# Will this change to a Trainium2 kernel pass its check?

The kernel runs 3 model parts in a row (tinyllama, hgrn, minicpm2) on the 8 cores of one Trainium2 chip. It is written with Tile and Bass and kept as a source tree under src/, which a build step joins into one file. The check builds it, runs it in the instruction-level simulator with the race detector on, and compares the outputs with a reference. The source before the change passes.

## The change

~~~diff
--- a/src/minicpm2/plan.py
+++ b/src/minicpm2/plan.py
@@ -5,14 +5,14 @@
 ROW = PAST + 1
 QKV = G * 2 * E + 2 * E + E
 PLAN = [
-    Buf("m_v_sb", (P, B, POS_TILES * E), BF16, "h_close", "m_attend"),
+    Buf("m_v_sb", (P, B, POS_TILES * E), BF16, "m_qkv", "m_attend"),
     Buf("m_kT", (P, PAIRS, ROW), BF16, "t_mix", "m_attend"),
     Buf("m_w_once", (P, KT, (G + 2) * E), BF16, "h_ffn", "h_ffn1"),
     Buf("m_w_qkv", (P, KT, QKV), BF16, "h_ffn1", "m_qkv"),
     Buf("m_w_o", (E, G, D), BF16, "h_ffn", "m_mix"),
-    *weights.bufs("m_w_gate", KT, HID, 1, "h_mix", "m_ffn"),
-    *weights.bufs("m_w_up", KT, HID, 1, "h_mix", "m_ffn"),
-    Buf("m_w_down", (P, HID_TILES, D), BF16, "h_close", "m_ffn"),
+    *weights.bufs("m_w_gate", KT, HID, 1, "m_qkv", "m_ffn"),
+    *weights.bufs("m_w_up", KT, HID, 1, "m_qkv", "m_ffn"),
+    Buf("m_w_down", (P, HID_TILES, D), BF16, "m_qkv", "m_ffn"),
     Buf("m_rot", (P, P), BF16, "start", "m_qkv"),
     Buf("m_pick", (P, E), BF16, "start", "m_mix"),
     Buf("m_spread", (B, HEADS), BF16, "start", "m_attend"),
--- a/src/schedule.py
+++ b/src/schedule.py
@@ -99,7 +99,7 @@
     h_enter.send_sums(kit, 1)
     mark, send_mix = project(kit, 1)
     send_mix()
-    push(m_ffn.loads(kit) + m_qkv.loads(kit) + m_oproj.loads(kit), after=mark)
+    push(m_qkv.loads(kit) + m_oproj.loads(kit), after=mark)
     for c in range(COUNT):
         h_oproj.run(kit, c)
     behind, ahead = (h_ffn.gate_up(kit, c) for c in range(COUNT))
@@ -124,7 +124,7 @@
     outputs.store_kept(kit, 0, kit.outs[0])
     tok = done.turn(1, kit.kept["h_y"][1])
     mark = m_qkv.run(kit)
-    kit.stream.push(m_cache.value_loads(kit) + m_ffn.down_loads(kit), after=mark)
+    kit.stream.push(m_cache.value_loads(kit) + m_ffn.loads(kit) + m_ffn.down_loads(kit), after=mark)
     done.store(1, tok, kit.outs[1], after=mark)
     m_attention.scores(kit)
     m_attention.mix(kit)
~~~

## Review

The diff moves four tiles (the value tile m_v_sb and three weight tiles) in src/minicpm2/plan.py from phases h_close and h_mix to a start at m_qkv, and moves the pushes of m_ffn.loads in src/schedule.py. This read around both hunks is to find out in which order the phases, marks and pushes stand in src/schedule.py.

~~~text
$ cat -n src/schedule.py | sed -n '60,139p'
60	    push(vectors(kit) + m_cache.key_loads(kit) + loads[:4])
61	    t_attention.start(kit)
62	    t_attention.scores(kit, 2)
63	    t_attention.scores(kit, 1)
64	    t_attention.mix(kit, 2)
65	    t_attention.scores(kit, 0)
66	    t_attention.mix(kit, 1)
67	    t_oproj.send(kit, 1)
68	    t_attention.mix(kit, 0)
69	    t_oproj.send(kit, 0)
70	    kit.vectors.finish()
71	    h_project.biases(kit)
72	    m_setup.matrices(kit)
73	    evac = Evac(kit.nc)
74	    m_cache.turn_keys(kit, evac, range(0, 6))
75	    for c in range(COUNT):
76	        t_oproj.run(kit, c)
77	    m_cache.turn_keys(kit, evac, range(6, 12))
78	    wave = t_ffn.gate_up(kit, 0).wave_steps(4)
79	    mark = wave[0]()
80	    push(loads[4:] + t_ffn.down_loads(kit) + h_project.loads(kit) + h_oproj.loads(kit) + h_ffn.loads(kit), after=mark)
81	    steps.run(wave[1:])
82	    t_ffn.down(kit, 0)
83	def second_layer(kit):
84	    push = kit.stream.push
85	    wave = t_ffn.gate_up(kit, 1).wave_steps(4)
86	    steps.run(wave[:1])
87	    h_enter.fold_gain(kit)
88	    steps.run(wave[1:3])
89	    t_ffn.close(kit, 0)
90	    h_enter.send(kit, 0)
91	    steps.run(wave[3:])
92	    push(h_ffn.down_loads(kit))
93	    h_enter.send_sums(kit, 0)
94	    t_ffn.down(kit, 1)
95	    send_mix = project(kit, 0)[1]
96	    t_ffn.close(kit, 1)
97	    h_enter.send(kit, 1)
98	    send_mix()
99	    h_enter.send_sums(kit, 1)
100	    mark, send_mix = project(kit, 1)
101	    send_mix()
102	    push(m_ffn.loads(kit) + m_qkv.loads(kit) + m_oproj.loads(kit), after=mark)
103	    for c in range(COUNT):
104	        h_oproj.run(kit, c)
105	    behind, ahead = (h_ffn.gate_up(kit, c) for c in range(COUNT))
106	    steps.run(behind.steps()[:2])
107	    m_setup.blanks(kit)
108	    steps.run(ahead.steps())
109	    steps.run(behind.steps()[2:])
110	    with kit.tc.issue_after(behind.made.ins):
111	        m_qkv.double(kit)
112	    rest = h_ffn.down(kit, 0).steps()
113	    steps.run(h_ffn.down(kit, 1).steps())
114	    m_qkv.enter(kit)
115	    return rest
116	def project(kit, c):
117	    groups = h_project.steps(kit, c)
118	    first = groups[0]()
119	    kept = outputs.keep(kit, c, kit.kept["h_in"][c][0])
120	    steps.run(groups[1:])
121	    return first, lambda: h_oproj.send(kit, c, after=kept)
122	def third_layer(kit, rest):
123	    done = Outputs(kit)
124	    outputs.store_kept(kit, 0, kit.outs[0])
125	    tok = done.turn(1, kit.kept["h_y"][1])
126	    mark = m_qkv.run(kit)
127	    kit.stream.push(m_cache.value_loads(kit) + m_ffn.down_loads(kit), after=mark)
128	    done.store(1, tok, kit.outs[1], after=mark)
129	    m_attention.scores(kit)
130	    m_attention.mix(kit)
131	    m_oproj.run(kit, meanwhile=lambda: steps.run(rest))
132	    m_ffn.run(kit, meanwhile=lambda: last_stores(kit, done))
133	    m_close.run(kit)
134	def last_stores(kit, done):
135	    done.store(0, done.turn(0, kit.kept["h_y"][0]), kit.outs[1])
136	    outputs.store_kept(kit, 1, kit.outs[0])
~~~

src/schedule.py showed the order: m_qkv.run at line 126, pushes at 127, while the list rest from h_ffn.down(kit, 0) runs at line 131 inside m_oproj.run, after the new pushes. Following Buf in the src/minicpm2/plan.py hunk, this grep is to find which tiles are planned, with what phases, and where Buf and the phase list are defined.

~~~text
$ grep -rnE 'Buf\(|weights\.bufs|class Buf|def bufs|h_close|PHASES' src
src/minicpm2/plan.py:8:    Buf("m_v_sb", (P, B, POS_TILES * E), BF16, "h_close", "m_attend"),
src/minicpm2/plan.py:9:    Buf("m_kT", (P, PAIRS, ROW), BF16, "t_mix", "m_attend"),
src/minicpm2/plan.py:10:    Buf("m_w_once", (P, KT, (G + 2) * E), BF16, "h_ffn", "h_ffn1"),
src/minicpm2/plan.py:11:    Buf("m_w_qkv", (P, KT, QKV), BF16, "h_ffn1", "m_qkv"),
src/minicpm2/plan.py:12:    Buf("m_w_o", (E, G, D), BF16, "h_ffn", "m_mix"),
src/minicpm2/plan.py:13:    *weights.bufs("m_w_gate", KT, HID, 1, "h_mix", "m_ffn"),
src/minicpm2/plan.py:14:    *weights.bufs("m_w_up", KT, HID, 1, "h_mix", "m_ffn"),
src/minicpm2/plan.py:15:    Buf("m_w_down", (P, HID_TILES, D), BF16, "h_close", "m_ffn"),
src/minicpm2/plan.py:16:    Buf("m_rot", (P, P), BF16, "start", "m_qkv"),
src/minicpm2/plan.py:17:    Buf("m_pick", (P, E), BF16, "start", "m_mix"),
src/minicpm2/plan.py:18:    Buf("m_spread", (B, HEADS), BF16, "start", "m_attend"),
src/minicpm2/plan.py:19:    Buf("m_qb", (P, (PAIRS + 1) * HEADS), BF16, "h_ffn1", "m_attend"),
src/minicpm2/plan.py:20:    Buf("m_x_own", (P, 2, B), BF16, "h_close", "m_qkv"),
src/minicpm2/plan.py:21:    Buf("m_sq", (P, KT, B), BF16, "m_qkv", "m_ffn"),
src/minicpm2/plan.py:22:    Buf("m_xg", (P, KT, B), BF16, "m_qkv", "m_qkv"),
src/minicpm2/plan.py:23:    Buf("m_rstd_col", (B, 1), F32, "m_qkv", "m_qkv"),
src/minicpm2/plan.py:24:    Buf("m_rstd_split", (B, 2, 1), BF16, "m_qkv", "m_qkv"),
src/minicpm2/plan.py:25:    Buf("m_rstd", (P, B), F32, "m_qkv", "m_qkv"),
src/minicpm2/plan.py:26:    Buf("m_raw", (P, G + 1, B), BF16, "m_qkv", "m_qkv"),
src/minicpm2/plan.py:27:    Buf("m_v_new", (B, 2, E), BF16, "m_qkv", "m_attend"),
src/minicpm2/plan.py:28:    Buf("m_v_rep", (HEADS, P), BF16, "m_qkv", "m_attend"),
src/minicpm2/plan.py:29:    Buf("m_p", (HEADS, ROW), BF16, "m_attend", "m_attend"),
src/minicpm2/plan.py:30:    Buf("m_top", (HEADS, 1), F32, "m_attend", "m_attend"),
src/minicpm2/plan.py:31:    Buf("m_sum", (HEADS, 1), F32, "m_attend", "m_attend"),
src/minicpm2/plan.py:32:    Buf("m_pT", (P, POS_TILES + 3, HEADS), BF16, "m_attend", "m_attend"),
src/minicpm2/plan.py:33:    Buf("m_diag", (HEADS, 2, HEADS), BF16, "h_ffn1", "m_attend"),
src/minicpm2/plan.py:34:    Buf("m_halves", (P, HEADS), BF16, "m_attend", "m_mix"),
src/minicpm2/plan.py:35:    Buf("m_mix", (E, B, G), BF16, "m_mix", "m_mix"),
src/minicpm2/plan.py:36:    Buf("m_part", (P, KT, B), BF16, "m_mix", "m_ffn"),
src/minicpm2/plan.py:37:    Buf("m_x1", (P, KT, B), F32, "m_mix", "m_close"),
src/minicpm2/plan.py:38:    Buf("m_gx", (P, KT, B), BF16, "m_ffn", "m_ffn"),
src/minicpm2/plan.py:39:    Buf("m_sq2", (P, KT, B), BF16, "m_ffn", "m_ffn"),
src/minicpm2/plan.py:40:    Buf("m_rstd2", (B, 1), F32, "m_ffn", "m_ffn"),
src/minicpm2/plan.py:41:    Buf("m_rstd2_split", (B, 2, 1), BF16, "m_ffn", "m_ffn"),
src/minicpm2/plan.py:42:    Buf("m_rstd_t", (P, B), F32, "m_ffn", "m_ffn"),
src/minicpm2/plan.py:43:    Buf("m_both", (P, 2, HID_TILES, B), F32, "m_ffn", "m_ffn"),
src/minicpm2/plan.py:44:    Buf("m_act", (P, HID_TILES, B), F32, "m_ffn", "m_ffn"),
src/minicpm2/plan.py:45:    Buf("m_hid", (P, HID_TILES, B), BF16, "m_ffn", "m_ffn"),
src/minicpm2/plan.py:46:    Buf("m_last", (P, KT, B), BF16, "m_ffn", "m_close"),
src/minicpm2/plan.py:47:    Buf("m_y", (P, KT, B), BF16, "m_close", "end"),
(94 lines in all)
~~~

The list gave minicpm2 tiles with phases but was cut at 40 lines, so the definition of Buf and the neighbours were not shown. Line 131 of schedule.py runs rest of h_ffn.down inside m_oproj.run; this grep, on names from the diff and the h_ffn calls, is to find which hgrn tiles and phase ends stand in the hgrn tree.

~~~text
$ grep -rnE 'Buf\(|weights\.bufs|h_w_down|h_w_gate' src/hgrn
src/hgrn/plan.py:8:    *weights.bufs("h_w_yuf", KT, 3 * CH + PAD, 1, "t_attend", "h_mix"),
src/hgrn/plan.py:9:    Buf("h_w_o", (CT, 2 * CORES, OWN), BF16, "t_attend", "h_ffn"),
src/hgrn/plan.py:10:    *weights.bufs("h_w_gate", KT, HID, 1, "t_attend", "h_ffn1"),
src/hgrn/plan.py:11:    *weights.bufs("h_w_up", KT, HID, 1, "t_attend", "h_ffn1"),
src/hgrn/plan.py:12:    *weights.bufs("h_w_down", CORES * len(HID_TILES), OWN, 1, "t_wave3", "h_close"),
src/hgrn/plan.py:13:    Buf("h_half_bias", (CT, 2), F32, "start", "h_mix"),
src/hgrn/plan.py:18:    *[Buf(f"h_{name}{m}", (CT, 3 if name == "pre" else 1, WIDEST), F32, "h_project", "h_mix") for m in range(2) for name in SCRATCH],
src/hgrn/ffn.py:10:    tile = kit.take("h_w_down.0")
src/hgrn/ffn.py:11:    kit.kept["h_w_down"] = Weights(kit, "h_w_down", CORES * len(HID_TILES), 1, [tile])
src/hgrn/ffn.py:24:    return glu.Down(kit, box(kit, c), kit.kept["h_w_down"], HID_TILES, kit.kept["h_x1"][c][:], y[:])
~~~

The cut list of planned tiles did not show where Buf and its phases are defined. Following Buf and PLAN from src/minicpm2/plan.py, this grep is to find the code that turns a phase pair into an address, and the code that orders the reuse of that address.

~~~text
$ grep -rnE 'Buf =|class |def |"m_qkv"|"h_mix"|after' src/common
src/common/kit.py:8:class Kit:
src/common/kit.py:21:    def start(self):
src/common/kit.py:26:    def find_core(self):
src/common/kit.py:28:    def take(self, name):
src/common/kit.py:30:    def bank(self, ring, shape, **kw):
src/common/kit.py:32:    def own(self, width):
src/common/kit.py:34:    def own_clipped(self, width, total):
src/common/kit.py:36:    def glu_work(self, t):
src/common/outputs.py:9:def keep(kit, c, y_all):
src/common/outputs.py:12:def store_kept(kit, c, out):
src/common/outputs.py:23:class Outputs:
src/common/outputs.py:24:    def __init__(self, kit):
src/common/outputs.py:26:    def turn(self, c, y):
src/common/outputs.py:35:    def store(self, c, tok, out, after=None):
src/common/outputs.py:39:            self.kit.line.gather(got, tok[:, i, :], "R p f -> S p R f", after)
src/common/arena.py:10:class Buf:
src/common/arena.py:17:    def bytes(self):
src/common/arena.py:22:    def meets(self, other):
src/common/arena.py:24:def each(name, shape, dtype, born, dies):
src/common/arena.py:26:def split_col(name, born, dies):
src/common/arena.py:29:def fit(order):
src/common/arena.py:41:def pack(bufs, rounds=600):
src/common/arena.py:58:class Arena:
src/common/arena.py:59:    def __init__(self, pool, bufs):
src/common/arena.py:62:    def take(self, name):
src/common/arena.py:65:    def again(self, name):
src/common/arena.py:68:    def take_chunks(self, name, count):
src/common/banks.py:4:class Banks:
src/common/banks.py:5:    def __init__(self, pool):
src/common/banks.py:7:    def take(self, ring, shape, dtype=mybir.dt.float32):
src/common/stream.py:6:class Load:
src/common/stream.py:9:class Stream:
src/common/stream.py:10:    def __init__(self, tc):
src/common/stream.py:13:    def push(self, loads, after=None):
src/common/stream.py:20:            if after is not None:
src/common/stream.py:21:                self.tc.add_manual_dep(section, after.ins.name, SYNC, reason="leave the DMA engines to the exchange")
src/common/stream.py:22:def strips(out, src, count):
src/common/stream.py:26:def whole(tile, src, count=1):
src/common/evac.py:1:class Evac:
src/common/evac.py:2:    def __init__(self, nc, pattern="va"):
(124 lines in all)
~~~

The greps showed that Buf is at line 10 of src/common/arena.py, with meets at 22 and pack at 41, and h_w_down.0 lasts from t_wave3 to h_close. This read, from Buf in the diff, is to find how overlapping lifetimes become addresses and whether pack can fail or is fixed by PLAN alone.

~~~text
$ cat -n src/common/arena.py | sed -n '1,76p'
1	from dataclasses import dataclass
2	from concourse import mybir
3	from src.common.chunks import BLOCK, COUNT, H, fill
4	from src.common.epochs import INDEX
5	ALIGN = 64
6	LIMIT = 212_736
7	SMALL = 1024
8	SEED = 7
9	@dataclass(frozen=True)
10	class Buf:
11	    name: str
12	    shape: tuple
13	    dtype: object
14	    born: str
15	    dies: str
16	    @property
17	    def bytes(self):
18	        n = mybir.dt.size(self.dtype)
19	        for extent in self.shape[1:]:
20	            n *= extent
21	        return -(-n // ALIGN) * ALIGN
22	    def meets(self, other):
23	        return INDEX[self.born] <= INDEX[other.dies] and INDEX[other.born] <= INDEX[self.dies]
24	def each(name, shape, dtype, born, dies):
25	    return [Buf(f"{name}{c}", fill(shape, c), dtype, born, dies) for c in range(COUNT)]
26	def split_col(name, born, dies):
27	    out = each(name, (BLOCK, H), mybir.dt.float32, born, dies)
28	    return out + [Buf(f"{name}{c}_split", fill((BLOCK, 2, H), c), mybir.dt.bfloat16, born, dies) for c in range(COUNT)]
29	def fit(order):
30	    at, top, placed = {}, 0, []
31	    for b in order:
32	        spot = 0
33	        for lo, hi in sorted((at[p.name], at[p.name] + p.bytes) for p in placed if p.meets(b)):
34	            if spot + b.bytes <= lo:
35	                break
36	            spot = max(spot, hi)
37	        at[b.name] = spot
38	        top = max(top, spot + b.bytes)
39	        placed.append(b)
40	    return at, top
41	def pack(bufs, rounds=600):
42	    order = sorted(bufs, key=lambda b: (b.bytes < SMALL, INDEX[b.born] - INDEX[b.dies], -b.bytes))
43	    large = sum(b.bytes >= SMALL for b in bufs)
44	    at, top = fit(order)
45	    seed = SEED
46	    for _ in range(rounds):
47	        if top <= LIMIT:
48	            break
49	        seed = (seed * 1103515245 + 12345) % 2**31
50	        i, j = seed // 7 % large, seed // 7919 % large
51	        trial = list(order)
52	        trial.insert(j, trial.pop(i))
53	        found = fit(trial)
54	        if found[1] <= top:
55	            order, (at, top) = trial, found
56	    assert top <= LIMIT, f"the plan needs {top} bytes a partition"
57	    return at
58	class Arena:
59	    def __init__(self, pool, bufs):
60	        self.pool, self.bufs, self.at = pool, {b.name: b for b in bufs}, pack(bufs)
61	        assert len(self.bufs) == len(bufs), "two buffers of one name"
62	    def take(self, name):
63	        b = self.bufs.pop(name)
64	        return self.pool.tile(list(b.shape), b.dtype, name=name, offset=self.at[name])
65	    def again(self, name):
66	        b = self.bufs[name]
67	        return self.pool.tile(list(b.shape), b.dtype, name=name, offset=self.at[name])
68	    def take_chunks(self, name, count):
69	        return [self.take(f"{name}{i}") for i in range(count)]
~~~

arena.py lines 22-23 and 29-57 showed that two tiles may share bytes when their phase intervals do not meet, and that pack works from the sizes, order, births and deaths of the planned tiles. INDEX comes from src/common/epochs.py per line 4. This read is to find how h_close and m_qkv stand in that order.

~~~text
$ cat -n src/common/epochs.py | sed -n '1,40p'
1	ORDER = (
2	    "start",
3	    "t_qkv",
4	    "t_attend",
5	    "t_mix",
6	    "t_ffn",
7	    "t_wave0",
8	    "t_wave1",
9	    "t_wave2",
10	    "t_wave3",
11	    "h_project",
12	    "h_mix",
13	    "h_ffn",
14	    "h_ffn1",
15	    "h_close",
16	    "m_qkv",
17	    "m_attend",
18	    "m_mix",
19	    "m_ffn",
20	    "m_close",
21	    "end",
22	)
23	INDEX = {name: i for i, name in enumerate(ORDER)}
~~~

In the src/hgrn grep, h_w_down was planned until h_close at line 12 of src/hgrn/plan.py, and its user is line 24 of src/hgrn/ffn.py. The list rest at schedule.py line 112 comes from that call. This read is to find which tiles the deferred h_ffn.down(kit, 0) touches.

~~~text
$ cat -n src/hgrn/ffn.py | sed -n '1,40p'
1	from src.common import glu, norms
2	from src.common.stream import Load
3	from src.common.types import CORES, P
4	from src.common.weights import Weights, rows, zipped
5	from src.hgrn.config import D, HID_TILES, KT, OWN, OWNERS
6	def loads(kit):
7	    kit.kept["h_w_gu"] = pair = [Weights(kit, f"h_w_{name}", KT, 1) for name in ("gate", "up")]
8	    return zipped(*[w.loads((0, rows(kit.ins[f"hgrn_w_m{name}"]))) for w, name in zip(pair, ("gate", "up"))])
9	def down_loads(kit):
10	    tile = kit.take("h_w_down.0")
11	    kit.kept["h_w_down"] = Weights(kit, "h_w_down", CORES * len(HID_TILES), 1, [tile])
12	    return [Load(tile, ((tile[:], rows(kit.ins["hgrn_w_mdown"][:, kit.own_clipped(OWN, D)])),))]
13	def gate_up(kit, c):
14	    gx_all, ss_all = kit.kept["h_feed"][c]
15	    rstd, hid = kit.take(f"h_rstd{c}"), kit.take(f"h_hid{c}")
16	    factors = norms.Factors(kit, ss_all[0:OWNERS], f"h_rstd_col{c}", rstd, D)
17	    feed = [(k, gx_all[:, k // 2, k % 2, :]) for k in range(KT)]
18	    return glu.GateUp(kit, feed, kit.kept["h_w_gu"], HID_TILES, factors, hid, box(kit, c))
19	def box(kit, c):
20	    return kit.boxes.hidden(c)
21	def down(kit, c):
22	    y = kit.take(f"h_y{c}")
23	    kit.kept.setdefault("h_y", []).append(y)
24	    return glu.Down(kit, box(kit, c), kit.kept["h_w_down"], HID_TILES, kit.kept["h_x1"][c][:], y[:])
~~~

epochs.py puts h_close (line 15) directly before m_qkv (line 16), and ffn.py line 24 gives rest h_w_down, box, h_x1 and h_y. Hazard named: a tile born at m_qkv may now lie on h_w_down, which dies at h_close. This read of src/hgrn/plan.py is to find the deaths of h_x1, h_hid and h_y.

~~~text
$ cat -n src/hgrn/plan.py | sed -n '1,50p'
1	from src.common import weights
2	from src.common.arena import Buf, each, split_col
3	from src.common.chunks import T, WIDEST
4	from src.common.types import BF16, CORES, F32, P
5	from src.hgrn.config import CH, CT, D, HID, HID_TILES, KT, OWN, PAD
6	SCRATCH = ("pre", "keep", "lose")
7	PLAN = [
8	    *weights.bufs("h_w_yuf", KT, 3 * CH + PAD, 1, "t_attend", "h_mix"),
9	    Buf("h_w_o", (CT, 2 * CORES, OWN), BF16, "t_attend", "h_ffn"),
10	    *weights.bufs("h_w_gate", KT, HID, 1, "t_attend", "h_ffn1"),
11	    *weights.bufs("h_w_up", KT, HID, 1, "t_attend", "h_ffn1"),
12	    *weights.bufs("h_w_down", CORES * len(HID_TILES), OWN, 1, "t_wave3", "h_close"),
13	    Buf("h_half_bias", (CT, 2), F32, "start", "h_mix"),
14	    *each("h_sq0", (P, 2, T), BF16, "t_wave0", "h_mix"),
15	    *each("h_ss0", (1, 2, T), BF16, "t_wave0", "h_mix"),
16	    *split_col("h_rstd0_col", "h_project", "h_mix"),
17	    *each("h_rstd0", (P, T), F32, "h_project", "h_mix"),
18	    *[Buf(f"h_{name}{m}", (CT, 3 if name == "pre" else 1, WIDEST), F32, "h_project", "h_mix") for m in range(2) for name in SCRATCH],
19	    *[b for m in range(2) for b in each(f"h_trail{m}_", (CT, 1, T), F32, "h_project", "h_mix")],
20	    *each("h_mixT", (CT, 2, T), BF16, "h_project", "h_mix"),
21	    *each("h_x1", (P, 2, T), F32, "h_mix", "h_close"),
22	    *each("h_sq", (P, 2, T), BF16, "h_mix", "h_ffn"),
23	    *each("h_gx", (P, 2, T), BF16, "h_mix", "h_ffn1"),
24	    *each("h_ss", (1, 2, T), BF16, "h_mix", "h_ffn1"),
25	    *split_col("h_rstd_col", "h_ffn", "h_ffn1"),
26	    *each("h_rstd", (P, T), F32, "h_ffn", "h_ffn1"),
27	    *each("h_hid", (P, len(HID_TILES), T), BF16, "h_ffn", "h_close"),
28	    *each("h_y", (P, 2, T), BF16, "h_ffn", "m_close"),
29	]
~~~

Lines 12 and 21 of src/hgrn/plan.py let h_w_down and h_x1 die at h_close although rest may read them at schedule.py line 131. Following glu.Down from ffn.py line 24, this grep is to find what steps of Down does with its tiles, each at which line.

~~~text
$ grep -rnE '^class |^    def |^        (def|return|for|yield)|matmul|weights|\bw\b|self\.(x|res|add|out|down|box)' src/common/glu.py
2:from src.common.matmul import accumulate
4:class GateUp:
5:    def __init__(self, kit, feed, weights, tiles, factors, hid, box=None):
6:        self.kit, self.feed, self.weights, self.tiles, self.factors, self.hid = kit, feed, weights, tiles, factors, hid
7:        self.box = box
9:    def steps(self):
10:        return [lambda i=i: self.tile(i) for i in range(len(self.tiles))]
11:    def wave_steps(self, parts):
12:        return [*[lambda n=n: self.wave(n, parts) for n in range(parts)], self.settle]
13:    def wave(self, n, parts):
20:        for ps, first in zip(self.banks, self.tiles):
22:                for half, w in enumerate(self.weights):
24:                    done.append(nc.tensor.matmul(ps[:, half, :], w.at(k, first, P), x, start=at == half == 0, stop=last, skip_group_check=True))
27:        return done[0]
28:    def settle(self):
30:        for i, ps in enumerate(self.banks):
35:    def tile(self, i):
40:        for half, w in enumerate(self.weights):
41:            done = accumulate(nc, ps[:, half, :], [(w.at(k, lo, P), x) for k, x in self.feed])
45:        return done
46:    def send(self):
49:            self.kit.line.gather(self.box[:, :, i : i + 2, :], self.hid[:, i : i + 2, :])
50:    def halves(self, i, ps):
55:        def join():
57:            if self.box is not None and i % 2:
60:        return join
63:    def group(s):
65:        return [(lambda bank, j=j: bank[:, j, :], [(w_down.at(i, col, P), hid[:, i, :]) for i in tiles]) for j, col in enumerate(cols)]
72:        nc.tensor.matmul(ps[:].rearrange("p j t -> p (j t)"), kit.consts.ident[:], got[:, r].rearrange("p j t -> p (j t)"), start=r == 0, stop=r == got.shape[1] - 1)
74:class Down:
75:    def __init__(self, kit, box, w_down, tiles, x1, out):
76:        self.kit, self.box, self.w, self.tiles, self.x1, self.out = kit, box, w_down, tiles, x1, out
78:    def steps(self):
80:        return [*[lambda i=i: self.pair(i) for i in pairs], self.leave]
81:    def pair(self, first):
82:        nc, t, last = self.kit.nc, self.out.shape[-1], len(self.tiles)
85:        for r in range(self.box.shape[1]):
88:                    begin, end = first == r == i == j == 0, r == self.box.shape[1] - 1 and i == last - 1
89:                    lhsT = self.w.at(r * last + i, j * P, P)
90:                    done = nc.tensor.matmul(self.ps[:, j, :], lhsT, self.box[:, r, i, :], start=begin, stop=end, skip_group_check=True)
(42 lines in all)
~~~

The result showed glu.py lines 81-90 reading self.w, that is h_w_down, in matmuls on nc.tensor, once the lambdas that steps() returns are called. arena.py line 64 places tiles with pool.tile and offset. This grep in docs is to find what Tile does when a tile is taken over bytes whose old tile is still read later.

~~~text
$ grep -rnE 'offset=|overlap|stale|released? |older tile|after release|deadlock' docs
(library or docs, not printed)
~~~

Line 167 of docs/SKILL.md mentions pool.tile with offset, but the printed part did not give its waits. That leaves the reuse of h_w_down bytes open. This grep in lib/concourse, on offset in pool.tile, is to find how an overlapping older tile is released or ordered.

~~~text
$ grep -rnE '(offset.*(tile|overlap|releas|wait)|(overlap|releas).*(earlier|older|later|new|next) tile|deadlock|after (it|its) (is|was)? ?releas|releases? (the|every|each|any).*tile)' lib/concourse/tile.py
(library or docs, not printed)
~~~

The rule for offset tiles was not shown and stays open. With h_w_down and m_v_sb at lines 12 and 8 of their plans, this grep is to find the extents and the t_ weights that decide whether pack overlaps them.

~~~text
$ grep -rnE '^(HID|D|E|B|G|OWN|KT|PAST|CT|CH|PAD|HID_TILES|POS_TILES|PAIRS|CORES|T|P)\b[^(]*=|(bufs|Buf)\("t_[wkv]' src
src/minicpm2/config.py:2:B = 24
src/minicpm2/config.py:3:PAIRS = 12
src/minicpm2/config.py:4:D = 1536
src/minicpm2/config.py:5:KT = 12
src/minicpm2/config.py:6:G = 3
src/minicpm2/config.py:7:E = 64
src/minicpm2/config.py:8:PAST = 640
src/minicpm2/config.py:9:POS_TILES = 5
src/minicpm2/config.py:11:HID = 480
src/minicpm2/config.py:12:HID_TILES = 4
src/common/chunks.py:8:T, H = "t", "h"
src/common/boxes.py:4:HID_TILES = 4
src/common/types.py:5:P = 128
src/common/types.py:6:CORES = 8
src/common/types.py:8:PAIRS = ("core_a", "core_b")
src/tinyllama/config.py:2:D = 2048
src/tinyllama/config.py:3:KT = 16
src/tinyllama/config.py:5:E = 64
src/tinyllama/config.py:6:HID = 704
src/tinyllama/config.py:7:OWN = 256
src/tinyllama/config.py:8:HID_TILES = (0, 128, 256, 384, 512, HID - 128)
src/tinyllama/plan.py:15:    Buf("t_w_q", (P, KT, HEADS * E), BF16, "start", "t_qkv"),
src/tinyllama/plan.py:17:    Buf("t_w_kk", (P, KT, 2 * E), BF16, "start", "t_qkv"),
src/tinyllama/plan.py:25:    Buf("t_v", (P, TILES, E), BF16, "t_qkv", "t_attend"),
src/tinyllama/plan.py:30:    *weights.bufs("t_w_o", KT, OWN, 1, "start", "t_mix"),
src/tinyllama/plan.py:39:    *weights.bufs("t_w_down", len(HID_TILES), D, len(HID_TILES), "start", "h_project"),
src/hgrn/config.py:2:D = 1536
src/hgrn/config.py:3:KT = 12
src/hgrn/config.py:5:OWN = 256
src/hgrn/config.py:6:CH = 192
src/hgrn/config.py:7:CT = 96
src/hgrn/config.py:8:PAD = 128 - CT
src/hgrn/config.py:9:HID = 512
src/hgrn/config.py:10:HID_TILES = (0, 128, 256, 384)
~~~

The grep gave extents: m_v_sb is 24*5*64*2 = 15360 bytes and h_w_down is 8*4*256*2 = 16384 bytes a partition. It did not show the widths behind T or the complete tinyllama plan, so the offsets stay open, as does Tile's rule for a tile taken over bytes that are still to be read. Does the changed kernel stop on a wait of m_v_sb for h_w_down?

## Verdict

1. The change moves the birth of m_v_sb and m_w_down from h_close, and of m_w_gate and m_w_up from h_mix, to m_qkv. The m_ffn loads move to the push at schedule.py line 127.
2. h_w_down and h_x1 die at h_close (hgrn/plan.py lines 12 and 21). Buf.meets (arena.py lines 22-23) counts equal phases as meeting, so before the change these four tiles could not share their bytes. epochs.py lines 15-16 put m_qkv after h_close, so now they may.
3. The planned death is too early: rest (schedule.py line 112) holds h_ffn.down(kit, 0) and runs inside m_oproj.run at line 131. glu.py lines 89-90 then read h_w_down on nc.tensor; Down also holds h_x1 (ffn.py line 24).
4. Risk that weighs most: m_v_sb on h_w_down. Its load would likely wait for rest, while attention (lines 129-130), which likely reads m_v_sb, stands before rest: a cycle.
5. A gate, up or down tile on h_w_down or h_x1 likely only delays its load, because m_ffn.run (line 132) follows rest and the value loads lead the push.
6. Open are the offsets: the first order of pack (arena.py line 42) puts long spans first among tiles of 1024 bytes or more, so there the shortened tiles come after h_w_down, but the widths behind T and the complete tinyllama plan were not read. Tile's rule for overlapping offsets was not read either; without a wait for later reads the result would be a bad read. The cycle is weighed as likelier.

Forecast: deadlock.

## The check

~~~text
tile_stack_tinyllama_hgrn_minicpm2.py: 47 modules, 1579 lines
E   concourse.bass_interp.DeadlockException: Deadlock detected!
E   Tile m_v_sb_2713 (needed by I-3433, InstRemoteWaitInc from src/common/stream.py:17) is waiting for a slot of tag 'offset=158016 bytes=15360 bufs=1 align_bytes=32' of pool 'arena' (bufs=1); live tiles on the bytes of that tag's free slots: h_w_down.0_1666.
E   Tile m_w_gate.0_2714 (needed by I-3438, InstRemoteWaitInc from src/common/stream.py:17) is waiting for a slot of tag 'offset=116800 bytes=11520 bufs=1 align_bytes=32' of pool 'arena' (bufs=1); live tiles on the bytes of that tag's free slots: h_x10_2098.
E   If tiles on the same bytes must be live at the same time, give one of them other bytes, for example with offset= or a larger ring window.
Core 0 deadlocked waiting for tile slot m_v_sb_2713 (space=SB, bytes=1966080, tag=Some("offset=158016 bytes=15360 bufs=1 align_bytes=32_arena_95")) in I-3433
Core 0 deadlocked waiting for tile slot m_w_gate.0_2714 (space=SB, bytes=1474560, tag=Some("offset=116800 bytes=11520 bufs=1 align_bytes=32_arena_95")) in I-3438
(cores stuck: [0]; every core's waits and its program are in check.log)
1 failed
~~~

## Finding the cause

The build's message answered yes: m_v_sb waits for h_w_down.0 and m_w_gate.0 waits for h_x10, both live. The cure depends on when rest is over, so this grep, from m_oproj.run at schedule.py line 131, is to find where meanwhile is called and which tiles m_oproj takes around it.

~~~text
$ grep -rnE 'def |take|meanwhile|gather|matmul|wait' src/minicpm2/oproj.py
1:from src.common.matmul import accumulate
5:def loads(kit):
6:    kit.kept["m_w_o"] = w = kit.take("m_w_o")
8:def run(kit, meanwhile):
10:    w, mix, part, got = kit.kept.pop("m_w_o"), kit.take("m_mix"), kit.take("m_part"), kit.boxes.next(0, B, KT)
12:    nc.tensor.matmul(one[:], kit.kept["m_mats"][1][:], kit.kept["m_halves"][:], start=True, stop=True)
18:    kit.line.gather(got, part[:])
19:    meanwhile()
20:    kit.kept["m_x1"] = x1 = kit.take("m_x1")
22:def add_parts(kit, got, x, out):
~~~

The build's message named h_w_down.0 and h_x10 as the live tiles that block the loads. This grep of check.log is to find whether its output names further waiting instructions or live tiles, so that the patch gives room to each tile that the deferred rest still reads.

~~~text
$ grep -rnE 'live tiles|waiting for|h_w_down|h_x1|h_hid|m_v_sb' check.log
2:Core 0, ins I-3434, InstNoOp from src/common/stream.py:17 deadlocked waiting for instruction I-3433, InstRemoteWaitInc from src/common/stream.py:17 to start in instruction I-3434
3:Core 0, ins I-2719, BassTileCriticalSection from src/common/stream.py:17 deadlocked waiting for instruction I-3433, InstRemoteWaitInc from src/common/stream.py:17 to start in instruction I-2719
4:Core 0, ins I-2719, BassTileCriticalSection from src/common/stream.py:17 deadlocked waiting for instruction I-3434, InstNoOp from src/common/stream.py:17 to start in instruction I-2719
5:Core 0, ins I-2721, InstRemoteWaitInc from src/common/stream.py:17 deadlocked waiting for instruction I-3433, InstRemoteWaitInc from src/common/stream.py:17 to complete in instruction I-2721
6:Core 0, ins I-2721, InstRemoteWaitInc from src/common/stream.py:17 deadlocked waiting for instruction I-2719, BassTileCriticalSection from src/common/stream.py:17 to start in instruction I-2721
7:Core 0, ins I-3435, InstNoOp from src/common/stream.py:17 deadlocked waiting for instruction I-2719, BassTileCriticalSection from src/common/stream.py:17 to start in instruction I-3435
8:Core 0, ins I-3436, InstRemoteWaitInc from src/common/stream.py:17 deadlocked waiting for instruction I-2721, InstRemoteWaitInc from src/common/stream.py:17 to complete in instruction I-3436
9:Core 0, ins I-3436, InstRemoteWaitInc from src/common/stream.py:17 deadlocked waiting for instruction I-3435, InstNoOp from src/common/stream.py:17 to start in instruction I-3436
10:Core 0, ins I-3439, InstNoOp from src/common/stream.py:17 deadlocked waiting for instruction I-3438, InstRemoteWaitInc from src/common/stream.py:17 to start in instruction I-3439
11:Core 0, ins I-3439, InstNoOp from src/common/stream.py:17 deadlocked waiting for instruction I-3435, InstNoOp from src/common/stream.py:17 to start in instruction I-3439
12:Core 0, ins I-2723, BassTileCriticalSection from src/common/stream.py:17 deadlocked waiting for instruction I-3439, InstNoOp from src/common/stream.py:17 to start in instruction I-2723
13:Core 0, ins I-2723, BassTileCriticalSection from src/common/stream.py:17 deadlocked waiting for instruction I-3438, InstRemoteWaitInc from src/common/stream.py:17 to start in instruction I-2723
14:Core 0, ins I-2725, InstRemoteWaitInc from src/common/stream.py:17 deadlocked waiting for instruction I-3438, InstRemoteWaitInc from src/common/stream.py:17 to complete in instruction I-2725
15:Core 0, ins I-2725, InstRemoteWaitInc from src/common/stream.py:17 deadlocked waiting for instruction I-2723, BassTileCriticalSection from src/common/stream.py:17 to start in instruction I-2725
16:Core 0, ins I-3440, InstNoOp from src/common/stream.py:17 deadlocked waiting for instruction I-2723, BassTileCriticalSection from src/common/stream.py:17 to start in instruction I-3440
[cut]
~~~

rest at schedule.py line 112 reads the box of ffn.py line 24, kept by kit.boxes.hidden. This grep is to find the readers of h_w_down, h_x1 and h_hid and where the boxes lie in memory.

~~~text
$ grep -rnE 'h_x1|h_hid|h_w_down|"h_close"|def hidden|Arena\(|m_v_sb' src
src/minicpm2/plan.py:8:    Buf("m_v_sb", (P, B, POS_TILES * E), BF16, "m_qkv", "m_attend"),
src/minicpm2/plan.py:20:    Buf("m_x_own", (P, 2, B), BF16, "h_close", "m_qkv"),
src/minicpm2/attention.py:26:    values = kit.kept["m_v_sb"][:].rearrange("p b n -> p (b n)")
src/minicpm2/cache.py:13:    kit.kept["m_v_sb"] = tile = kit.take("m_v_sb")
src/schedule.py:35:        arena = Arena(sbuf, plan)
src/common/outputs.py:7:    Buf("y_all", (BLOCK, max(BLOCKS), CORES * 2 * P), BF16, "h_close", "m_close"),
src/common/epochs.py:15:    "h_close",
src/common/boxes.py:38:    def hidden(self, c):
src/hgrn/plan.py:12:    *weights.bufs("h_w_down", CORES * len(HID_TILES), OWN, 1, "t_wave3", "h_close"),
src/hgrn/plan.py:21:    *each("h_x1", (P, 2, T), F32, "h_mix", "h_close"),
src/hgrn/plan.py:27:    *each("h_hid", (P, len(HID_TILES), T), BF16, "h_ffn", "h_close"),
src/hgrn/ffn.py:10:    tile = kit.take("h_w_down.0")
src/hgrn/ffn.py:11:    kit.kept["h_w_down"] = Weights(kit, "h_w_down", CORES * len(HID_TILES), 1, [tile])
src/hgrn/ffn.py:15:    rstd, hid = kit.take(f"h_rstd{c}"), kit.take(f"h_hid{c}")
src/hgrn/ffn.py:24:    return glu.Down(kit, box(kit, c), kit.kept["h_w_down"], HID_TILES, kit.kept["h_x1"][c][:], y[:])
src/hgrn/oproj.py:32:    kit.kept.setdefault("h_x1", []).append(x1)
~~~

oproj.py line 19 showed meanwhile before m_x1 is taken at line 20; check.log has attention.py line 34 waiting for the value load I-2721; src gave outputs.py and hgrn tiles with h_close. This read of Down, used by schedule.py line 112, is to find which tiles pair and leave read and take.

~~~text
$ cat -n src/common/glu.py | sed -n '61,105p'
61	def parts(kit, name, hid, w_down, part):
62	    tiles = range(hid.shape[1])
63	    def group(s):
64	        cols = [(2 * s + j) * P for j in range(2)]
65	        return [(lambda bank, j=j: bank[:, j, :], [(w_down.at(i, col, P), hid[:, i, :]) for i in tiles]) for j, col in enumerate(cols)]
66	    groups = [(group(s), part[:, s]) for s in range(part.shape[1])]
67	    kit.pipeline.run(name, groups, [P, 2, hid.shape[-1]], [hid, *w_down.tiles], kit.boxes.hid)
68	def close(kit, got, x1, out):
69	    nc = kit.nc
70	    ps = kit.bank("tr", list(x1.shape))
71	    for r in range(got.shape[1]):
72	        nc.tensor.matmul(ps[:].rearrange("p j t -> p (j t)"), kit.consts.ident[:], got[:, r].rearrange("p j t -> p (j t)"), start=r == 0, stop=r == got.shape[1] - 1)
73	    return nc.vector.tensor_add(out, ps[:], x1)
74	class Down:
75	    def __init__(self, kit, box, w_down, tiles, x1, out):
76	        self.kit, self.box, self.w, self.tiles, self.x1, self.out = kit, box, w_down, tiles, x1, out
77	        self.arrived = {}
78	    def steps(self):
79	        pairs = range(0, len(self.tiles), 2)
80	        return [*[lambda i=i: self.pair(i) for i in pairs], self.leave]
81	    def pair(self, first):
82	        nc, t, last = self.kit.nc, self.out.shape[-1], len(self.tiles)
83	        if first == 0:
84	            self.ps = self.kit.bank("acc", [P, 2, t])
85	        for r in range(self.box.shape[1]):
86	            for i in range(first, min(first + 2, last)):
87	                for j in range(2):
88	                    begin, end = first == r == i == j == 0, r == self.box.shape[1] - 1 and i == last - 1
89	                    lhsT = self.w.at(r * last + i, j * P, P)
90	                    done = nc.tensor.matmul(self.ps[:, j, :], lhsT, self.box[:, r, i, :], start=begin, stop=end, skip_group_check=True)
91	                    self.arrived.setdefault(first // 2, done)
92	    def leave(self):
93	        self.kit.nc.vector.tensor_add(self.out, self.ps[:], self.x1)
~~~

hidden stands at line 38 of src/common/boxes.py, and rest reads its box in m_oproj.run. This read is to find whether the boxes lie in the arena with a planned death or elsewhere, since a box with too short a life might need the same cure.

~~~text
$ cat -n src/common/boxes.py | sed -n '1,55p'
1	from src.common.arena import Buf, each
2	from src.common.chunks import BLOCK, COUNT, STARTS, T, TOKENS, WIDTHS
3	from src.common.types import BF16, CORES, P
4	HID_TILES = 4
5	PLAN = [
6	    *[b for i in range(2) for b in each(f"box{i}", (P, CORES, 2, T), BF16, "start", "end")],
7	    *[b for i in range(2) for b in each(f"row_box{i}", (CORES, 2, T), BF16, "start", "end")],
8	    Buf("hid_box", (P, CORES * HID_TILES * TOKENS), BF16, "start", "end"),
9	]
10	class Boxes:
11	    def __init__(self, arena):
12	        self.wide = [[arena.take(f"box{i}{c}") for i in range(2)] for c in range(COUNT)]
13	        self.rows = [[arena.take(f"row_box{i}{c}") for i in range(2)] for c in range(COUNT)]
14	        self.hid = arena.take("hid_box")
15	        self.turn, self.row_turn = [0] * COUNT, [0] * COUNT
16	    def all(self):
17	        pairs = [box for kind in (self.wide, self.rows) for pair in kind for box in pair]
18	        return [box[:] for box in (*pairs, self.hid)]
19	    def next(self, c, width=None, parts=2):
20	        box = self.wide[c][self.turn[c] % 2]
21	        self.turn[c] += 1
22	        width = width or WIDTHS[c]
23	        flat = box[:].rearrange("p r j t -> p (r j t)")
24	        return flat[:, 0 : CORES * parts * width].rearrange("p (r j t) -> p r j t", r=CORES, j=parts)
25	    def next_row(self, c):
26	        box = self.rows[c][self.row_turn[c] % 2]
27	        self.row_turn[c] += 1
28	        return box[:]
29	    def outputs(self):
30	        flat = self.hidden(COUNT - 1)[0:BLOCK].rearrange("p r i t -> p (r i t)")
31	        n = CORES * 2 * P
32	        spare = self.wide[COUNT - 1][self.turn[COUNT - 1] % 2]
33	        places = [flat[:, i : i + n] for i in range(0, flat.shape[1], n)] + [spare[0:BLOCK].rearrange("p r j t -> p (r j t)")]
34	        return [x.rearrange("p (r f) -> p r f", r=CORES) for x in places]
35	    def spare(self, c):
36	        n = CORES * 2
37	        return self.hid[:, n * STARTS[c] : n * (STARTS[c] + WIDTHS[c])].rearrange("p (r j t) -> p r j t", r=CORES, j=2)
38	    def hidden(self, c):
39	        n = CORES * HID_TILES
40	        return self.hid[:, n * STARTS[c] : n * (STARTS[c] + WIDTHS[c])].rearrange("p (r i t) -> p r i t", r=CORES, i=HID_TILES)
~~~

The reads showed that pair reads w at glu.py lines 89-90 and leave adds x1 at line 93, while the boxes live from start to end (boxes.py lines 5-9). So the planned deaths that fall before the reads of rest are those of h_w_down and h_x1. Does the kernel build and pass once both last until m_mix?

The message names m_v_sb waiting for bytes on which h_w_down.0 is live, and m_w_gate.0 waiting for h_x10. The list rest (schedule.py line 112) is h_ffn.down(kit, 0) and runs as meanwhile in m_oproj.run (oproj.py line 19), reading h_w_down at glu.py lines 89-90 and h_x1 at line 93. Yet hgrn/plan.py lines 12 and 21 end both at h_close. The change moved the births of m_v_sb and of the ffn weights to m_qkv, one phase after h_close, so Buf.meets no longer separated them. The value load then waits for h_w_down, the attention matmuls (attention.py line 34) wait for the value load, and rest, which would free h_w_down, is issued behind them. The birth of m_v_sb in minicpm2/plan.py line 8 set off this cycle.

~~~diff
--- a/src/hgrn/plan.py
+++ b/src/hgrn/plan.py
@@ -9,7 +9,7 @@
     Buf("h_w_o", (CT, 2 * CORES, OWN), BF16, "t_attend", "h_ffn"),
     *weights.bufs("h_w_gate", KT, HID, 1, "t_attend", "h_ffn1"),
     *weights.bufs("h_w_up", KT, HID, 1, "t_attend", "h_ffn1"),
-    *weights.bufs("h_w_down", CORES * len(HID_TILES), OWN, 1, "t_wave3", "h_close"),
+    *weights.bufs("h_w_down", CORES * len(HID_TILES), OWN, 1, "t_wave3", "m_mix"),
     Buf("h_half_bias", (CT, 2), F32, "start", "h_mix"),
     *each("h_sq0", (P, 2, T), BF16, "t_wave0", "h_mix"),
     *each("h_ss0", (1, 2, T), BF16, "t_wave0", "h_mix"),
@@ -18,7 +18,7 @@
     *[Buf(f"h_{name}{m}", (CT, 3 if name == "pre" else 1, WIDEST), F32, "h_project", "h_mix") for m in range(2) for name in SCRATCH],
     *[b for m in range(2) for b in each(f"h_trail{m}_", (CT, 1, T), F32, "h_project", "h_mix")],
     *each("h_mixT", (CT, 2, T), BF16, "h_project", "h_mix"),
-    *each("h_x1", (P, 2, T), F32, "h_mix", "h_close"),
+    *each("h_x1", (P, 2, T), F32, "h_mix", "m_mix"),
     *each("h_sq", (P, 2, T), BF16, "h_mix", "h_ffn"),
     *each("h_gx", (P, 2, T), BF16, "h_mix", "h_ffn1"),
     *each("h_ss", (1, 2, T), BF16, "h_mix", "h_ffn1"),
~~~

The packing likely stays under the limit of 212736 bytes, m_v_sb and the ffn weights get bytes apart from h_w_down and h_x1, their loads start after the mark of m_qkv without waiting for rest, and the check likely passes. The remaining risk is that the longer lives push the packing over the limit.

~~~text
tile_stack_tinyllama_hgrn_minicpm2.py: 47 modules, 1579 lines
Relative error of output 0 in the simulator: 4.787e-03
Relative error of output 1 in the simulator: 6.377e-03
Relative error of output 2 in the simulator: 6.126e-03
1 passed
~~~

The fix was run again with one part left out at a time (lines of the changed kernel):
- src/hgrn/plan.py:12: needed; without it: E   concourse.bass_interp.DeadlockException: Deadlock detected!
- src/hgrn/plan.py:21: not needed, the check passes without it.

What is left of the fix, which passes:

~~~diff
--- a/src/hgrn/plan.py
+++ b/src/hgrn/plan.py
@@ -9,7 +9,7 @@
     Buf("h_w_o", (CT, 2 * CORES, OWN), BF16, "t_attend", "h_ffn"),
     *weights.bufs("h_w_gate", KT, HID, 1, "t_attend", "h_ffn1"),
     *weights.bufs("h_w_up", KT, HID, 1, "t_attend", "h_ffn1"),
-    *weights.bufs("h_w_down", CORES * len(HID_TILES), OWN, 1, "t_wave3", "h_close"),
+    *weights.bufs("h_w_down", CORES * len(HID_TILES), OWN, 1, "t_wave3", "m_mix"),
     Buf("h_half_bias", (CT, 2), F32, "start", "h_mix"),
     *each("h_sq0", (P, 2, T), BF16, "t_wave0", "h_mix"),
     *each("h_ss0", (1, 2, T), BF16, "t_wave0", "h_mix"),
~~~

## Why

The change starts m_v_sb at m_qkv, one phase after h_w_down's planned death, so Buf.meets let them share bytes. But rest, from h_ffn.down(kit, 0), still reads h_w_down inside m_oproj.run, which schedule.py places after attention, where m_v_sb is read: the value load waited for rest, attention for the load, and rest stood behind attention. The build's message shows m_v_sb waiting for a slot on which h_w_down.0 is live. Extending h_w_down to m_mix alone passed; with only h_x1 extended the deadlock returned. That line also sets h_w_down apart from the ffn weights, so only the message ties m_v_sb to it.

In these runs the build deadlocked when the planned lives of m_v_sb and h_w_down did not meet although rest read h_w_down after attention, and the check passed when they met.

Read before the verdict: src/schedule.py:60-139, src/common/arena.py:1-76, src/common/epochs.py:1-40, src/hgrn/ffn.py:1-40, src/hgrn/plan.py:1-50.
